# Will this change to a Trainium2 kernel pass its check?

The kernel runs 3 model parts in a row (unet, rnnt, qwen05) on the 8 cores of one Trainium2 chip. It is written with Tile and Bass and kept as a source tree under src/, which a build step joins into one file. The check builds it, runs it in the instruction-level simulator with the race detector on, and compares the outputs with a reference. The source before the change passes.

## The change

~~~diff
--- a/src/common/attend.py
+++ b/src/common/attend.py
@@ -18,7 +18,27 @@
     def fillers(bank, count):
         for _ in range(count):
             nc.tensor.matmul(bank, lhsT=k.c.ident[:], rhs=fill[0][:, 0:512], start=True, stop=True)
+    def shape(n):
+        it, ps, rows = items[n], scores[n % len(scores)], items[n].q.shape[1]
+        return it, ps, rows, it.shape, soft[0:rows, n, :], ps[0:rows, 0 : it.shape[0], 0 : it.shape[1]]
+    def score(n):
+        it, ps, rows, (_, width), _, _ = shape(n)
+        for x, (b, first, keys) in enumerate(it.keys):
+            more = it.masked and x == len(it.keys) - 1
+            mm = nc.tensor.matmul(ps[0:rows, b, first : first + keys.shape[1]], lhsT=it.q, rhs=keys, start=True, stop=not more)
+        if it.masked:
+            mm = nc.tensor.matmul(ps[:, 0, width - 128 : width], lhsT=k.c.ident[:], rhs=mask, start=False, stop=True)
+        scored[n] = s.pe.up(mm)
+    ahead = min(total, len(scores))
+    for n in range(ahead):
+        score(n)
     for step in range(total + lag + 1):
+        n = step
+        if n < total:
+            _, _, _, _, w, view = shape(n)
+            s.dve.wait(s.pe, scored[n])
+            peaks[n] = s.dve.up(nc.vector.tensor_reduce(out=w[:, 0:1], in_=view, axis=AX.XY, op=ALU.max, negate=True))
+        beside(s, step, False)
         n = step - lag
         if 0 <= n < total:
             it, bank, rows = items[n], banks(turns[n % 2]), items[n].q.shape[1]
@@ -36,20 +56,11 @@
             copied[n] = line, line.up(copy(pt[n % 2][:, 0 : tiles * rows], turn.view(bank, 128, tiles * rows)))
             if fill:
                 fillers(scores[n % len(scores)][:, 0, :], fill[1])
+            if n + ahead < total:
+                score(n + ahead)
         n = step
         if n < total:
-            it, ps, rows = items[n], scores[n % len(scores)], items[n].q.shape[1]
-            (count, width), w = it.shape, soft[0:rows, n, :]
-            view = ps[0:rows, 0:count, 0:width]
-            for x, (b, first, keys) in enumerate(it.keys):
-                more = it.masked and x == len(it.keys) - 1
-                mm = nc.tensor.matmul(ps[0:rows, b, first : first + keys.shape[1]], lhsT=it.q, rhs=keys, start=True, stop=not more)
-            if it.masked:
-                mm = nc.tensor.matmul(ps[:, 0, width - 128 : width], lhsT=k.c.ident[:], rhs=mask, start=False, stop=True)
-            scored[n] = s.pe.up(mm)
-            s.dve.wait(s.pe, scored[n])
-            peaks[n] = s.dve.up(nc.vector.tensor_reduce(out=w[:, 0:1], in_=view, axis=AX.XY, op=ALU.max, negate=True))
-            beside(s, step, False)
+            _, _, rows, (count, width), w, view = shape(n)
             s.act.wait(s.dve, peaks[n])
             if n >= len(p):
                 s.act.wait(s.pe, turned[n - len(p)])
--- a/src/common/stream.py
+++ b/src/common/stream.py
@@ -1,7 +1,7 @@
 from typing import NamedTuple
 from src.common.arena import BYTES
 RING = 4
-PIECE = 340_000
+PIECE = 250_000
 class Load(NamedTuple):
     tensor: object
     out: object
--- a/src/qwen05/config.py
+++ b/src/qwen05/config.py
@@ -9,9 +9,9 @@
 HID = 608
 HT = ((0, 128), (128, 128), (256, 128), (384, 128), (512, 96))
 EPS = 1e-6
-FILL = 10
-STEP_FILL = (1, 3)
-WARM = (3, 6, 2, 0)
+FILL = 6
+STEP_FILL = (1, 2)
+WARM = (0, 6, 2, 0)
 ROW, MIX, PART, LANES = 0, 1, 2, 4
 OUT = 8
 FIRST = 640
--- a/src/qwen05/heads.py
+++ b/src/qwen05/heads.py
@@ -33,7 +33,7 @@
                 norm.step(s, steps[step, late])
         scores = [k.arena.pairs[x][:, b : b + 1, :] for x in (0, 3) for b in range(2)]
         fill = (self.w.v[:].rearrange("p t c -> p (t c)"), *cf.STEP_FILL)
-        done = attend.run(k, s, self.items(), p.p, p.pt, h.soft, p.mask[:], scores, (4, 5), (2, 0), 0, 4, lambda n: n > 1, fill, beside)
+        done = attend.run(k, s, self.items(), p.p, p.pt, h.soft, p.mask[:], scores, (4, 5), (2, 0), 0, 3, lambda n: n > 1, fill, beside)
         for t in range(2):
             s.finished(s.dve, done[3 - 2 * t], h.mix[t])
     def send(self):
--- a/src/qwen05/tables.py
+++ b/src/qwen05/tables.py
@@ -26,14 +26,14 @@
         for i in (0, 2):
             s.dve.up(v.tensor_scalar_mul(p.cols[:, i : i + 1], p.cols[:, i : i + 1], 0.125))
 def angles(k, p):
-    nc, v, psum = k.nc, k.nc.vector, k.arena.over(5, 6)
+    nc, v, psum = k.nc, k.nc.vector, k.arena.over(6)
     dve = [*p.angles, *p.angles4, p.cos, p.sin, *psum]
     with order.section(k, pe=[k.c.ident, *p.angles4, *psum], dve=dve) as s:
         for n, (src, wide, out, signs) in enumerate(((p.angles[0], p.angles4[0], p.cos, (1, 1)), (p.angles[1], p.angles4[1], p.sin, (-1, 1)))):
             for b in range(4):
                 count = s.dve.up(v.tensor_scalar_mul(wide[:, :, b, :], src[:], float(signs[b % 2])))
             s.pe.wait(s.dve, count)
-            ps = k.arena.banks(5 + n).bitcast(BF16)
+            ps = k.arena.banks(6 + n).bitcast(BF16)
             for i in range(4):
                 mm = nc.tensor.transpose(ps[:, i * 128 : i * 128 + 128], wide[:, i, :, :].rearrange("p b c -> p (b c)"), k.c.ident[:])
             s.dve.wait(s.pe, s.pe.up(mm))
--- a/src/schedule.py
+++ b/src/schedule.py
@@ -19,27 +19,25 @@
     send, beside = k.stream.send, k.stream.beside
     def in_unet(stage):
         if stage == "conv1":
-            send(unet_load.second(k, u) + [by_sp] + rnnt_load.w_in(k, r, 0, 1))
+            send(unet_load.second(k, u) + [by_sp] + rnnt_load.w_in(k, r, 1, 2))
             beside(values + rnnt_load.first(k, r))
             qwen_tables.fixed(k, q)
         elif stage == "norm3":
             rnnt_layer.prepare(k, r)
         elif stage == "conv2":
-            send(rnnt_load.w_in(k, r, 1, 3))
+            send(rnnt_load.w_in(k, r, 2, 5))
             beside(qwen_load.vectors(k, q))
         elif stage == "heads":
-            send(rnnt_load.second(k, r)[:1] + unet_load.fourth(k, u) + rnnt_load.w_in(k, r, 3, 5))
+            send(unet_load.fourth(k, u) + rnnt_load.second(k, r)[:1])
         elif stage == "residual":
-            k.stream.early = 2
             send(rnnt_load.second(k, r)[1:] + rnnt_load.third(k, r))
-            k.stream.early = 0
     def ahead():
         calls = rnnt_layer.ahead(k, r)
+        qwen_tables.angles(k, q)
         gates.append(k.stream.opened)
         return calls, [r.w_back, r.state0, *k.arena.over(4)]
     def in_qwen(i, stage):
         if stage == "start":
-            qwen_tables.angles(k, q)
             fill.run(k, k.arena.pairs[2], r.w_in, qwen_config.FILL)
         elif i == 0 and stage == "project b":
             send(qwen_load.up(k, w[0], 0))
@@ -55,7 +53,7 @@
         elif i == 1 and stage == "up a":
             send(qwen_load.down(k, w[1], 1))
     with tc.manual_schedule(), k.x.open(u.shared + q.shared):
-        send(unet_load.first(k, u))
+        send(unet_load.first(k, u) + rnnt_load.w_in(k, r, 0, 1))
         beside(unet_load.rows(k, u)[1])
         by_sp, alike, values = unet_load.third(k, u)
         beside(alike)
--- a/src/unet/config.py
+++ b/src/unet/config.py
@@ -6,8 +6,8 @@
 HEAD = 64
 LAST = 512
 MINE = 96
-STEP_FILL = (1, 2)
-FILL = (6, 5, 3)
+STEP_FILL = (1, 1)
+FILL = (2, 3, 2)
 RESID, MIX, ROWS = 10, 5, 3
 SPLIT = (4, 6)
 GAINS = ("g_r1", "b_r1", "b_c1c", "time", "g_r2", "b_r2", "b_c2c", "g_at", "b_at", "b_o")
--- a/src/unet/heads.py
+++ b/src/unet/heads.py
@@ -23,7 +23,7 @@
                 s.pe.wait(s.dve, ready[1])
         s.pe.wait(s.act, q)
         s.pe.wait(s.dve, keys)
-        counts = attend.run(k, s, items(p), p.p, p.pt, p.soft, None, [k.arena.pairs[n] for n in (0, 3, 2)], (2, 3), (2, 3), 448, 3, fill=(p.every[0][0], *cf.STEP_FILL), beside=beside)
+        counts = attend.run(k, s, items(p), p.p, p.pt, p.soft, None, [k.arena.pairs[n] for n in (0, 3, 2)], (2, 3), (2, 3), 448, 2, fill=(p.every[0][0], *cf.STEP_FILL), beside=beside)
         for t in range(6):
             s.finished(s.dve, counts[t], p.mix[t])
     k.x.scatter([(cf.MIX, p.mixes[16 * t : 16 * t + 16, :, :], p.mix[t][:]) for t in range(6)], "R (S s) d -> S s R d")
~~~

## Review

The diff rewrites the loop of src/common/attend.py so that scores are issued ahead of the step that reads them. This look opens the whole file to find which waits guard the overwrite of a scores bank in the old order.

~~~text
$ cat -n src/common/attend.py | sed -n '1,80p'
1	from typing import NamedTuple
2	from concourse import mybir
3	from src.common import matmul
4	from src.common import turn
5	ALU, ACTF, AX = mybir.AluOpType, mybir.ActivationFunctionType, mybir.AxisListType
6	class Item(NamedTuple):
7	    q: object
8	    keys: list
9	    shape: tuple
10	    masked: bool
11	    values: list
12	    bias: object
13	    out: object
14	def run(k, s, items, p, pt, soft, mask, scores, turns, outs, at, lag, by_act=lambda n: n % 3 != 1, fill=None, beside=lambda s, step, late: None):
15	    nc, banks = k.nc, k.arena.banks
16	    total = len(items)
17	    scored, peaks, exps, turned, copied, inverse, mixed, done = ([None] * total for _ in range(8))
18	    def fillers(bank, count):
19	        for _ in range(count):
20	            nc.tensor.matmul(bank, lhsT=k.c.ident[:], rhs=fill[0][:, 0:512], start=True, stop=True)
21	    for step in range(total + lag + 1):
22	        n = step - lag
23	        if 0 <= n < total:
24	            it, bank, rows = items[n], banks(turns[n % 2]), items[n].q.shape[1]
25	            tiles, w = len(it.values), soft[0:rows, n, :]
26	            if n == 0 and fill:
27	                fillers(banks(turns[1]), fill[2])
28	            if n >= 2 and turns == outs:
29	                s.pe.wait(s.dve, done[n - 2])
30	            s.pe.wait(s.act, exps[n])
31	            turned[n] = s.pe.up(turn.blocks(k, bank, [p[n % len(p)][0:rows, r * 128 : r * 128 + 128] for r in range(tiles)], rows))
32	            s.dve.wait(s.act, exps[n])
33	            inverse[n] = s.dve.up(nc.vector.reciprocal(w[:, 2:3], w[:, 1:2]))
34	            line, copy = (s.act, nc.scalar.copy) if by_act(n) else (s.dve, nc.vector.tensor_copy)
35	            line.wait(s.pe, turned[n])
36	            copied[n] = line, line.up(copy(pt[n % 2][:, 0 : tiles * rows], turn.view(bank, 128, tiles * rows)))
37	            if fill:
38	                fillers(scores[n % len(scores)][:, 0, :], fill[1])
39	        n = step
40	        if n < total:
41	            it, ps, rows = items[n], scores[n % len(scores)], items[n].q.shape[1]
42	            (count, width), w = it.shape, soft[0:rows, n, :]
43	            view = ps[0:rows, 0:count, 0:width]
44	            for x, (b, first, keys) in enumerate(it.keys):
45	                more = it.masked and x == len(it.keys) - 1
46	                mm = nc.tensor.matmul(ps[0:rows, b, first : first + keys.shape[1]], lhsT=it.q, rhs=keys, start=True, stop=not more)
47	            if it.masked:
48	                mm = nc.tensor.matmul(ps[:, 0, width - 128 : width], lhsT=k.c.ident[:], rhs=mask, start=False, stop=True)
49	            scored[n] = s.pe.up(mm)
50	            s.dve.wait(s.pe, scored[n])
51	            peaks[n] = s.dve.up(nc.vector.tensor_reduce(out=w[:, 0:1], in_=view, axis=AX.XY, op=ALU.max, negate=True))
52	            beside(s, step, False)
53	            s.act.wait(s.dve, peaks[n])
54	            if n >= len(p):
55	                s.act.wait(s.pe, turned[n - len(p)])
56	            out = p[n % len(p)][0:rows, 0 : width * count].rearrange("p (b c) -> p b c", c=width)
57	            exps[n] = s.act.up(nc.scalar.activation(out=out, in_=view, func=ACTF.Exp, bias=w[:, 0:1], scale=1.0, accum_out=w[:, 1:2]))
58	        beside(s, step, True)
59	        n = step - lag - 1
60	        if n >= 0:
61	            it, rows = items[n], items[n].q.shape[1]
62	            ps, w = banks(outs[n % 2])[0:rows, at : at + 64], soft[0:rows, n, :]
63	            if n >= 2 and turns != outs:
64	                s.pe.wait(s.dve, done[n - 2])
65	            s.pe.wait(*copied[n])
66	            mixed[n] = s.pe.up(matmul.accumulate(k, ps, ((pt[n % 2][:, r * rows : r * rows + rows], v) for r, v in enumerate(it.values))))
67	            s.dve.wait(s.pe, mixed[n])
68	            s.dve.wait(s.dve, inverse[n])
69	            done[n] = s.dve.up(nc.vector.scalar_tensor_tensor(out=it.out, in0=ps, scalar=w[:, 2:3], in1=it.bias, op0=ALU.mult, op1=ALU.add))
70	    return done
~~~

In the old order line 30 makes the tensor engine wait for exps[n] before a later item reuses that scores bank; the new score(n + ahead) stands behind the same wait. Open from the hunk: beside now runs ahead of the transposes, and score ahead of beside's waits. What does beside in src/unet/heads.py issue and wait for, and on which steps?

~~~text
$ cat -n src/unet/heads.py | sed -n '1,60p'
1	from src.common import attend
2	from src.common import order
3	from src.unet import config as cf
4	from src.unet import project
5	def item(p, q, keys, first, out):
6	    halves = [(b, 0, keys[:, b * cf.HALF : (b + 1) * cf.HALF]) for b in range(2)]
7	    return attend.Item(q=q, keys=halves, shape=(2, cf.HALF), masked=False, values=[p.v[:, r, first : first + cf.HEAD] for r in range(6)], bias=p.bv[0 : q.shape[1], first : first + cf.HEAD], out=out)
8	def items(p):
9	    own = [item(p, p.q[:, t * 128 : t * 128 + 128], p.k, 0, p.mix[t][:]) for t in range(6)]
10	    rows = [slice(j * cf.HEAD, (j + 1) * cf.HEAD) for j in range(2)]
11	    return own + [item(p, p.q2[x, :], p.k2[x, :], cf.HEAD * (j + 1), p.last[:, x]) for j, x in enumerate(rows)]
12	def run(k, p):
13	    parts = project.uses(k, p)
14	    parts["pe"] += [p.q, p.k, p.q2, p.k2, p.v, *p.p, *p.pt]
15	    parts["act"] += [p.soft, *p.p, *p.pt]
16	    parts["dve"] += [p.soft, *p.pt, p.last]
17	    with order.section(k, **parts) as s:
18	        q, keys = project.emit(k, s, p)
19	        ready = s.act.n, s.dve.n
20	        def beside(s, step, late):
21	            if late and step == 0:
22	                s.pe.wait(s.act, ready[0])
23	                s.pe.wait(s.dve, ready[1])
24	        s.pe.wait(s.act, q)
25	        s.pe.wait(s.dve, keys)
26	        counts = attend.run(k, s, items(p), p.p, p.pt, p.soft, None, [k.arena.pairs[n] for n in (0, 3, 2)], (2, 3), (2, 3), 448, 3, fill=(p.every[0][0], *cf.STEP_FILL), beside=beside)
27	        for t in range(6):
28	            s.finished(s.dve, counts[t], p.mix[t])
29	    k.x.scatter([(cf.MIX, p.mixes[16 * t : 16 * t + 16, :, :], p.mix[t][:]) for t in range(6)], "R (S s) d -> S s R d")
~~~

Lines 21-23 answer: the tensor engine waits for the scalar and vector counts reached at the end of project (ready) at the late call of step 0. The old loop wrote one scores pair, pair 0, before that wait; the new prologue writes pairs 0, 3 and 2 before it, behind the waits for q and keys in lines 24-25. Which banks does src/unet/project.py use, named by the import, and who reads them after q and keys?

~~~text
$ cat -n src/unet/project.py | sed -n '1,70p'
1	from concourse import bass, mybir
2	from src.common import columns
3	from src.common import matmul
4	from src.unet import config as cf
5	ALU, ACTF = mybir.AluOpType, mybir.ActivationFunctionType
6	TWO = "p (b c) -> p b c"
7	def own_positions(k, s, p, every):
8	    pid = k.nc.gpsimd.partition_id()
9	    for t in range(cf.KT):
10	        src = every[t][:].rearrange("p (n r s) -> p n r s", r=8, s=16)[:, :, bass.ds(pid, 1), :]
11	        s.pool.up(k.nc.gpsimd.tensor_copy(p.mine[:, t, :].rearrange("p (n r s) -> p n r s", r=1, s=16), src))
12	def uses(k, p):
13	    banks, every = k.arena.over(), p.every[0]
14	    return dict(
15	        pe=[p.qrows, k.c.ident, p.wqk, p.wk2, p.wq2, p.wv, p.mine, *every, *banks], act=[*banks, p.q, p.q2, p.k2, p.bq8, p.qcols],
16	        dve=[*banks, p.k, p.v, p.qcols, p.bq8, p.bv], pool=[p.mine, *every])
17	def emit(k, s, p):
18	    nc, v, pairs, every = k.nc, k.nc.vector, k.arena.pairs, p.every[0]
19	    turned = columns.to_columns(k, s, p.qcols[:], [p.qrows[:]], 2)
20	    s.dve.wait(s.dve, turned)
21	    v.tensor_scalar_mul(p.bq8[0:64, 0:1], p.qcols[0:64, 0:1], 0.125)
22	    s.act.wait(s.dve, s.dve.up(v.tensor_scalar_mul(p.bq8[:, 1:2], p.qcols[:, 2:3], 0.125)))
23	    own_positions(k, s, p, every)
24	    for t in range(cf.KT):
25	        for w, pair in ((p.wqk, pairs[0]), (p.wk2, pairs[3])):
26	            for b in range(2):
27	                mm = nc.tensor.matmul(pair[:, b, 0 : cf.HALF], lhsT=w[:, t, :], rhs=every[t][:, b * cf.HALF : (b + 1) * cf.HALF], start=t == 0, stop=t == cf.KT - 1)
28	                if pair is pairs[0] and t == b == 0:
29	                    k.stream.open(mm)
30	            if t == cf.KT - 1:
31	                s.pe.up(mm)
32	    own, both = s.pe.n - 1, s.pe.n
33	    s.act.wait(s.pe, own)
34	    q = s.act.up(nc.scalar.activation(out=p.q[:].rearrange(TWO, b=2), in_=pairs[0][0:64, :, 0 : cf.HALF], func=ACTF.Identity, scale=0.125, bias=p.bq8[0:64, 0:1]))
35	    s.dve.wait(s.pe, own)
36	    keys = s.dve.up(v.tensor_scalar(out=p.k[:].rearrange(TWO, b=2), in0=pairs[0][64:128, :, 0 : cf.HALF], scalar1=p.qcols[64:128, 0:1], scalar2=None, op0=ALU.add))
37	    s.act.wait(s.pe, both)
38	    s.act.up(nc.scalar.activation(out=p.k2[:].rearrange(TWO, b=2), in_=pairs[3][:, :, 0 : cf.HALF], func=ACTF.Identity, scale=1.0, bias=p.qcols[:, 1:2]))
39	    for b in range(3):
40	        ps = k.arena.banks(3 + b)
41	        for r in range(2):
42	            at = (2 * b + r) * 128
43	            mm = matmul.accumulate(k, ps[:, r * 192 : r * 192 + 192], ((every[t][:, at : at + 128], p.wv[:, t, :]) for t in range(cf.KT)))
44	        s.dve.wait(s.pe, s.pe.up(mm))
45	        s.dve.up(v.tensor_copy(p.v[:, 2 * b : 2 * b + 2, :], ps[:, 0 : cf.HALF].rearrange("p (r c) -> p r c", r=2)))
46	    ps = k.arena.banks(2)[:, 0 : cf.MINE]
47	    s.pe.wait(s.pool, s.pool.n)
48	    s.pe.wait(s.dve, turned)
49	    s.act.wait(s.pe, s.pe.up(matmul.accumulate(k, ps, ((p.wq2[:, t, :], p.mine[:, t, :]) for t in range(cf.KT)))))
50	    s.act.up(nc.scalar.activation(out=p.q2[:], in_=ps, func=ACTF.Identity, scale=0.125, bias=p.bq8[:, 1:2]))
51	    return q, keys
~~~

Lines 37-45 answer: the scalar engine reads pairs[3] for k2 after q, and the vector engine copies banks 3 to 5 into v after keys; lines 46-49 give the tensor engine no wait for either. Does wait or up, from the order.section of src/unet/heads.py line 17, add any order beyond the count named?

~~~text
$ cat -n src/common/order.py | sed -n '1,80p'
1	from contextlib import contextmanager
2	class Line:
3	    def __init__(self, tc, engine, name):
4	        self.engine, self.sem, self.n = engine, tc.alloc_semaphore(name), 0
5	    def up(self, inst):
6	        inst.then_inc(self.sem, 1)
7	        self.n += 1
8	        return self.n
9	    def wait(self, other, n):
10	        if n > 0:
11	            self.engine.wait_ge(other.sem, n)
12	    def own(self):
13	        self.wait(self, self.n)
14	class Lines:
15	    def __init__(self, tc):
16	        nc = tc.nc
17	        self.pe, self.act, self.dve = Line(tc, nc.tensor, "pe"), Line(tc, nc.scalar, "act"), Line(tc, nc.vector, "dve")
18	        self.pool = Line(tc, nc.gpsimd, "pool")
19	        self.early = []
20	    def finished(self, line, n, *tensors):
21	        self.early.append((line, n, tensors))
22	def look(k, name, tensors):
23	    nc, t = k.nc, k.c.looks[name]
24	    for out in [t, *tensors]:
25	        at = out[0:1, out.shape[1] - 1 : out.shape[1]] if out is not t else t[0:1, 0:1]
26	        if name == "act":
27	            nc.scalar.copy(at, t[0:1, 4:5])
28	        else:
29	            (nc.vector if name == "dve" else nc.gpsimd).memset(at, 0.0)
30	@contextmanager
31	def section(k, early={}, **uses):
32	    done, lines = {}, k.lines
33	    lines.early = []
34	    for name in uses:
35	        getattr(lines, name).n = 0
36	    with k.tc.tile_critical(done=done):
37	        for name in sorted(set(uses) - {"pe"}) if "pe" in uses else ():
38	            uses[name] = [*uses[name], k.c.looks[name]]
39	            look(k, name, early.get(name, ()))
40	        yield lines
41	        for line, n, tensors in [(getattr(lines, e), getattr(lines, e).n, t) for e, t in uses.items()] + lines.early:
42	            done.setdefault((line.sem, n), []).extend(t[:] for t in tensors)
43	def joined(k, *stages):
44	    uses = {}
45	    for stage in stages:
46	        for line, tensors in stage.uses().items():
47	            uses[line] = uses.get(line, []) + tensors
48	    with section(k, **uses) as s:
49	        for stage in stages:
50	            stage.emit(s)
51	    for stage in stages:
52	        stage.send()
53	class Stage:
54	    def __init__(self, k):
55	        self.k = k
56	    def uses(self):
57	        return {}
58	    def send(self):
59	        pass
60	class Table(Stage):
61	    def __init__(self, k, func):
62	        self.k, self.func = k, func
63	    def emit(self, s):
64	        self.k.table(self.func)
~~~

Lines 37-45 of src/unet/project.py leave late readers on pairs[3] and on banks 3 to 5. This look, from the import of BYTES out of src/common/arena.py in the diff, asks which banks pairs[2] and pairs[3] hold and what over() returns for the changed bank of src/qwen05/tables.py.

~~~text
$ cat -n src/common/arena.py | sed -n '1,70p'
1	from concourse import mybir
2	F32, BF16 = mybir.dt.float32, mybir.dt.bfloat16
3	BYTES = {F32: 4, BF16: 2}
4	BANK = 512
5	KB = 1024
6	SIZE = 207 * KB + 512
7	REGIONS = {
8	    "consts": (0, 1.75),
9	    "tables": (1.75, 11.25),
10	    "unet out": (11.25, 12.5),
11	    "unet weights": (12.5, 27.5),
12	    "rnnt rows": (12.5, 15.25),
13	    "qwen first": (15.25, 22.5),
14	    "rnnt weights": (27.5, 109),
15	    "unet gathers": (54, 62),
16	    "unet convs": (62, 68.5),
17	    "qwen weights 1": (27.5, 70.5),
18	    "qwen half 0": (70.75, 97.75),
19	    "qwen shared": (97.75, 109),
20	    "qwen half 1": (109, 141.5),
21	    "unet work": (109, 145.5),
22	    "rnnt work": (109, 141.5),
23	    "rnnt vectors": (145.5, 151.5),
24	    "rnnt state": (165.5, 166.25),
25	    "rnnt out": (22.5, 27.5),
26	    "unet slots": (151.75, 161.75),
27	    "qwen weights 0": (162, 205),
28	    "zeros": (162, 164),
29	    "unet more": (164, 165.5),
30	    "angles": (205, 207.5),
31	    "qwen slots": (162, 190),
32	}
33	class Arena:
34	    def __init__(self, tc):
35	        self.nc = tc.nc
36	        self.slab = self.nc.alloc_sbuf_tensor("arena", [128, SIZE], mybir.dt.uint8)
37	        self.base = self.nc.sbuf_base - SIZE
38	        sizes = {0: 2, 2: 1, 3: 1, 4: 2, 6: 2}
39	        self.psum = {n: self.nc.alloc_psum_tensor(f"banks{n}", [128, count, BANK], F32) for n, count in sizes.items()}
40	        self.pairs = {n // 2: self.psum[n] for n in (0, 4, 6)}
41	    def banks(self, n):
42	        return self.psum[n][:, 0, :] if n in self.psum else self.psum[n - 1][:, 1, :]
43	    def over(self, *banks):
44	        return [t for n, t in self.psum.items() if not banks or {n, n + t.shape[1] - 1} & set(banks)]
45	    def region(self, name):
46	        return Region(self, *(int(kb * KB) for kb in REGIONS[name]))
47	class Region:
48	    def __init__(self, arena, at, end):
49	        self.arena, self.at, self.end = arena, at, end
50	    def __call__(self, name, shape, dtype):
51	        size = BYTES[dtype]
52	        for n in shape[1:]:
53	            size *= n
54	        at, self.at = self.at, self.at + -(-size // 32) * 32
55	        assert at % 32 == 0 and self.at <= self.end, (name, self.at / KB, self.end / KB)
56	        return self.arena.nc.alloc_sbuf_tensor_at(name, list(shape), dtype, offset=self.arena.base + at)
~~~

In src/common/order.py lines 9-11 wait adds the named count alone, and src/common/arena.py line 40 makes pairs[2] banks 4-5 and pairs[3] banks 6-7, shared with project's late readers. Still open from the diff: w_in moves to the first send, residual loses early, angles moves. Which loads and sections surround those sends in src/schedule.py?

~~~text
$ cat -n src/schedule.py | sed -n '1,80p'
1	from src.common import fill
2	from src.common.kernel import Kernel
3	from src.qwen05 import config as qwen_config
4	from src.qwen05 import layer as qwen_layer
5	from src.qwen05 import load as qwen_load
6	from src.qwen05 import norm as qwen_norm
7	from src.qwen05 import plan as qwen_plan
8	from src.qwen05 import tables as qwen_tables
9	from src.rnnt import layer as rnnt_layer
10	from src.rnnt import load as rnnt_load
11	from src.rnnt import plan as rnnt_plan
12	from src.unet import layer as unet_layer
13	from src.unet import load as unet_load
14	from src.unet import plan as unet_plan
15	def run(tc, ins, outs):
16	    k = Kernel(tc, ins, outs)
17	    u, r, q = unet_plan.Plan(k), rnnt_plan.Plan(k), qwen_plan.Plan(k)
18	    w = [qwen_plan.Weights(k, i) for i in range(2)]
19	    send, beside = k.stream.send, k.stream.beside
20	    def in_unet(stage):
21	        if stage == "conv1":
22	            send(unet_load.second(k, u) + [by_sp] + rnnt_load.w_in(k, r, 0, 1))
23	            beside(values + rnnt_load.first(k, r))
24	            qwen_tables.fixed(k, q)
25	        elif stage == "norm3":
26	            rnnt_layer.prepare(k, r)
27	        elif stage == "conv2":
28	            send(rnnt_load.w_in(k, r, 1, 3))
29	            beside(qwen_load.vectors(k, q))
30	        elif stage == "heads":
31	            send(rnnt_load.second(k, r)[:1] + unet_load.fourth(k, u) + rnnt_load.w_in(k, r, 3, 5))
32	        elif stage == "residual":
33	            k.stream.early = 2
34	            send(rnnt_load.second(k, r)[1:] + rnnt_load.third(k, r))
35	            k.stream.early = 0
36	    def ahead():
37	        calls = rnnt_layer.ahead(k, r)
38	        gates.append(k.stream.opened)
39	        return calls, [r.w_back, r.state0, *k.arena.over(4)]
40	    def in_qwen(i, stage):
41	        if stage == "start":
42	            qwen_tables.angles(k, q)
43	            fill.run(k, k.arena.pairs[2], r.w_in, qwen_config.FILL)
44	        elif i == 0 and stage == "project b":
45	            send(qwen_load.up(k, w[0], 0))
46	        elif i == 0 and stage == "up a":
47	            send(qwen_load.down(k, w[0], 0) + qwen_load.projections(k, w[1], 1))
48	        elif i == 0 and stage == "up b":
49	            send(qwen_load.gate(k, w[1], 1))
50	        elif i == 1 and stage == "project a":
51	            send(qwen_load.mixed(k, w[1], 1, 0) + qwen_load.mixed(k, w[1], 1, 1))
52	        elif i == 1 and stage == "project b":
53	            send(qwen_load.up(k, w[1], 1))
54	            k.rows(1, enumerate(q.out1))
55	        elif i == 1 and stage == "up a":
56	            send(qwen_load.down(k, w[1], 1))
57	    with tc.manual_schedule(), k.x.open(u.shared + q.shared):
58	        send(unet_load.first(k, u))
59	        beside(unet_load.rows(k, u)[1])
60	        by_sp, alike, values = unet_load.third(k, u)
61	        beside(alike)
62	        k.table("Silu")
63	        gates = []
64	        unet_layer.run(k, u, in_unet, ahead)
65	        send(qwen_load.mixed(k, w[0], 0, 0) + qwen_load.mixed(k, w[0], 0, 1), gates * 2)
66	        k.table("Sigmoid")
67	        gates = rnnt_layer.steps(k, r, u.y, u.yrows, u.yout)
68	        unet_layer.send(k, u)
69	        send(qwen_load.gate(k, w[0], 0, 0, 3) + rnnt_load.fourth(k, r) + qwen_load.projections(k, w[0], 0) + qwen_load.gate(k, w[0], 0, 3), gates)
70	        k.table("Exp")
71	        qwen_tables.vectors(k, q)
72	        rnnt_layer.mlp(k, r, u.yrows)
73	        k.x.arrive(hold=True)
74	        k.store(0, u.slots, range(6))
75	        qwen_norm.first(k, q, r.yrows, r)
76	        qwen_layer.run(k, q, w, in_qwen)
77	        k.behind_sends()
78	        for h in q.halves:
79	            k.rows(2, zip(h.tiles, h.slots), k.nc.scalar if h.g else None)
~~~

Lines 22, 28 and 31 show three w_in sends, lines 33-35 the early setting, and line 42 shows angles inside the qwen start. Whether reordered loads block or overlap is still open. This look, from PIECE and early in the diff, asks how send in src/common/stream.py gates a load and which tiles or counts it waits for.

~~~text
$ cat -n src/common/stream.py | sed -n '1,80p'
1	from typing import NamedTuple
2	from src.common.arena import BYTES
3	RING = 4
4	PIECE = 340_000
5	class Load(NamedTuple):
6	    tensor: object
7	    out: object
8	    source: object
9	def whole(tensor, source):
10	    return Load(tensor, tensor[:], source)
11	def size(load):
12	    n = BYTES[load.tensor.dtype]
13	    for x in load.out.shape:
14	        n *= x
15	    return n
16	def pieces(load):
17	    n, count = load.out.shape[1], -(-size(load) // PIECE)
18	    step = -(-n // count)
19	    return [Load(load.tensor, load.out[:, x : min(x + step, n)], load.source[:, x : min(x + step, n)]) for x in range(0, n, step)]
20	class Stream:
21	    def __init__(self, k):
22	        self.tc, self.queue = k.tc, k.nc.sync
23	        self.ring = [k.tc.alloc_semaphore(f"load{i}") for i in range(RING)]
24	        self.gate, self.opened, self.turn = k.tc.alloc_semaphore("gate"), 0, 0
25	        self.early = 0
26	        self.other, self.batches = k.nc.scalar, 0
27	    def open(self, inst):
28	        inst.then_inc(self.gate, 1)
29	        self.opened += 1
30	        return self.opened
31	    def send(self, groups, gates=()):
32	        gates, parts = [*gates] + [self.opened + self.early] * (len(groups) - len(gates)), []
33	        for gate, group in zip(gates, groups):
34	            if sum(size(load) for load in group) <= PIECE:
35	                parts.append((gate, group))
36	            else:
37	                parts += [(gate, [piece]) for load in group for piece in pieces(load)]
38	        done, counts, passed = {}, {}, 0
39	        with self.tc.tile_critical(done=done):
40	            for gate, group in parts:
41	                if gate > passed:
42	                    self.queue.wait_ge(self.gate, gate)
43	                    passed = gate
44	                sem = self.ring[self.turn % RING]
45	                self.turn += 1
46	                if counts.get(sem):
47	                    self.queue.wait_ge(sem, counts[sem])
48	                for load in group:
49	                    self.queue.dma_start(out=load.out, in_=load.source).then_inc(sem, 16)
50	                counts[sem] = counts.get(sem, 0) + 16 * len(group)
51	                done[(sem, counts[sem])] = [t[:] for t in {load.tensor.name: load.tensor for load in group}.values()]
52	    def beside(self, loads):
53	        tensors = {load.tensor.name: load.tensor for load in loads}.values()
54	        landed = self.tc.alloc_semaphore(f"load_act{self.batches}")
55	        self.batches += 1
56	        with self.tc.tile_critical(done={(landed, 16 * len(loads)): [t[:] for t in tensors]}):
57	            if self.opened + self.early:
58	                self.other.wait_ge(self.gate, self.opened + self.early)
59	            for load in loads:
60	                self.other.dma_start(out=load.out, in_=load.source).then_inc(landed, 16)
~~~

In src/common/stream.py line 32 takes the gates passed to send and otherwise the count already opened plus early; lines 41-47 wait for that gate and for earlier loads of the same send on the ring semaphore. PIECE decides whether a group is split and into how many parts, and so also the ring turns. Still open is whether w_in(k, r, 0, 1), now in the first send, lies on memory that the unet still uses. Where is w_in placed and sliced, and where are the unet gathers and convs tensors placed?

~~~text
$ grep -rnE 'w_in|region\("(rnnt weights|unet gathers|unet convs|angles)|angles\(|ahead\(|stream\.open|attend\.run' src
src/qwen05/down.py:23:                    k.stream.open(mm)
src/qwen05/tables.py:28:def angles(k, p):
src/qwen05/project.py:28:                    k.stream.open(mm)
src/qwen05/plan.py:44:        put = k.arena.region("angles")
src/qwen05/heads.py:36:        done = attend.run(k, s, self.items(), p.p, p.pt, h.soft, p.mask[:], scores, (4, 5), (2, 0), 0, 4, lambda n: n > 1, fill, beside)
src/schedule.py:22:            send(unet_load.second(k, u) + [by_sp] + rnnt_load.w_in(k, r, 0, 1))
src/schedule.py:28:            send(rnnt_load.w_in(k, r, 1, 3))
src/schedule.py:31:            send(rnnt_load.second(k, r)[:1] + unet_load.fourth(k, u) + rnnt_load.w_in(k, r, 3, 5))
src/schedule.py:36:    def ahead():
src/schedule.py:37:        calls = rnnt_layer.ahead(k, r)
src/schedule.py:38:        gates.append(k.stream.opened)
src/schedule.py:42:            qwen_tables.angles(k, q)
src/schedule.py:43:            fill.run(k, k.arena.pairs[2], r.w_in, qwen_config.FILL)
src/common/matmul.py:6:            k.stream.open(last)
src/rnnt/first.py:21:def ahead(k, p, count):
src/rnnt/first.py:23:        k.stream.open(lstm.seed(k, p))
src/rnnt/lstm.py:33:            yield lambda i=i, m=m, t=t: add(k, gates(k, g)[:, i, :], p.w_in[:, t, m * 128 : m * 128 + 128], x[:, t, 0 : cf.ROWS])
src/rnnt/lstm.py:38:    with order.section(k, pe=[p.w_in, x, p.w_back, p.trail, *psum], act=[*work, *psum], dve=dve) as s:
src/rnnt/lstm.py:44:                    opened.append(k.stream.open(last))
src/rnnt/lstm.py:57:                                opened.append(k.stream.open(last))
src/rnnt/layer.py:9:def ahead(k, p):
src/rnnt/layer.py:10:    return first.ahead(k, p, cf.AHEAD)
src/rnnt/layer.py:18:    for uses in (project.uses(k, p), up.uses(k, p), down.uses(k, p), dict(pe=[p.w_in])):
src/rnnt/layer.py:23:        fill.emit(k, k.arena.banks(6), p.w_in, cf.FILL)
src/rnnt/plan.py:6:        put = k.arena.region("rnnt weights")
src/rnnt/plan.py:7:        self.w_in, self.w_back = put("r_win", [128, 5, 2560], BF16), put("r_wback", [128, 5, 2560], BF16)
src/rnnt/load.py:6:def w_in(k, p, lo, hi):
src/rnnt/load.py:7:    return [matrix(p.w_in, k.group("rnnt_")["w_in"])[lo:hi]]
src/unet/layer.py:22:    leave.run(k, p, *ahead())
src/unet/project.py:29:                    k.stream.open(mm)
src/unet/plan.py:11:        put = k.arena.region("unet convs")
src/unet/plan.py:23:        gathers = (put, k.arena.region("unet gathers"))
src/unet/conv.py:16:            k.stream.open(mm)
src/unet/heads.py:26:        counts = attend.run(k, s, items(p), p.p, p.pt, p.soft, None, [k.arena.pairs[n] for n in (0, 3, 2)], (2, 3), (2, 3), 448, 3, fill=(p.every[0][0], *cf.STEP_FILL), beside=beside)
~~~

src/rnnt/plan.py lines 6-7 answer in part: r_win takes 25 KB from 27.5 KB, so ends at 52.5 KB, below the gathers at 54 KB and convs at 62 KB. Still open is angles, moved into ahead at src/unet/layer.py line 22. Where does src/qwen05/plan.py, near line 44, place angles, angles4, cos and sin, and can unet tiles lie there?

~~~text
$ cat -n src/qwen05/plan.py | sed -n '20,75p'
20	        self.sq, self.norm = put(name("sq"), [128, cf.WIDE], BF16), put(name("norm"), [128, 4], F32)
21	        self.ht = first(name("ht"), [128, 8, cf.KT, cf.ROWS], BF16)
22	        self.raw = [put(name(f"raw{i}"), [128, cf.HALF], BF16) for i in range(2)]
23	        self.t1 = [put(name(f"t1{i}"), [128, cf.HALF], BF16) for i in range(2)]
24	        self.t2 = [put(name(f"t2{i}"), [128, cf.HALF], BF16) for i in range(2)]
25	        self.q, self.k = put(name("q"), [128, cf.HALF], BF16), put(name("k"), [128, cf.HALF], BF16)
26	        self.vt, self.v = put(name("vt"), [128, cf.HALF], BF16), put(name("v"), [128, 2, 128], BF16)
27	        self.soft = put(name("soft"), [128, 4, 4], F32)
28	        self.mix = [put(name(f"mix{t}"), [128, 128], BF16) for t in range(2)]
29	        self.mixes, self.mixt = shared(name("mixes"), [cf.ROWS, 8, 128], BF16), put(name("mixt"), [128, 7, cf.ROWS], BF16)
30	        self.hid = put(name("hid"), [128, 5, cf.HALF], BF16)
31	        self.part = [put(name(f"part{t}"), [128, cf.C], BF16) for t in range(2)]
32	        self.parts = [shared(name(f"parts{t}"), [128, cf.C], BF16) for t in range(2)]
33	        self.slots = [slots(name(f"slots{t}"), [128, cf.C], BF16) for t in range(2)]
34	        self.shared = [self.ht, self.mixes, *self.parts, *self.slots]
35	class Plan:
36	    def __init__(self, k):
37	        put = k.arena.region("tables")
38	        self.mask, self.perm = put("q_mask", [128, 128], BF16), put("q_perm", [128, 128], BF16)
39	        self.same, self.fold = put("q_same", [128, 16], F32), put("q_fold", [128, 2, cf.ROWS], BF16)
40	        self.cos, self.sin = put("q_cos", [128, cf.T], BF16), put("q_sin", [128, cf.T], BF16)
41	        self.bv = put("q_bv", [128, 2, 128], BF16)
42	        self.rows, self.cols = put("q_rows", [4 + 4 * cf.KT, 128], BF16), put("q_cols", [128, 4 + 4 * cf.KT], F32)
43	        self.gains = self.cols[:, 4:].rearrange("p (n t) -> p n t", t=cf.KT)
44	        put = k.arena.region("angles")
45	        self.angles = [put(f"q_angle{i}", [128, 4, 32], BF16) for i in range(2)]
46	        self.angles4 = [put(f"q_angle4{i}", [128, 4, 4, 32], BF16) for i in range(2)]
47	        places = [k.arena.region(f"qwen half {g}") for g in range(2)]
48	        put = places[1]
49	        self.p = [put(f"q_p{i}", [128, 512], BF16) for i in range(4)]
50	        self.pt = [put(f"q_pt{i}", [128, 512], BF16) for i in range(2)]
51	        self.sg = [put(f"q_sg{i}", [128, cf.HALF], F32) for i in range(2)]
52	        others = [k.arena.region(f"qwen {name}") for name in ("first", "shared", "slots")]
53	        out = k.arena.region("rnnt out")
54	        self.halves = [Half(k, place, *others, g) for g, place in enumerate(places)]
55	        self.out1 = [out(f"q_out1{t}", [128, cf.FIRST], BF16) for t in range(4)]
56	        self.shared = [*self.out1, *(t for h in self.halves for t in h.shared)]
~~~

The same hunk of src/schedule.py calls angles while leave.run of src/unet/layer.py line 22 is being given its arguments, and the heads send sits in in_unet. This look asks where project, heads and ahead stand in src/unet/layer.py, and whether any section is open when angles runs.

~~~text
$ cat -n src/unet/layer.py | sed -n '1,40p'
1	from src.unet import enter
2	from src.unet import heads
3	from src.unet import leave
4	from src.unet import norms
5	def run(k, p, during, ahead):
6	    pairs = k.arena.pairs
7	    enter.run(k, p)
8	    norms.first(k, p)
9	    def beside(stage):
10	        k.stream.early = 1
11	        during(stage)
12	        k.stream.early = 0
13	    beside("conv1")
14	    norms.second(k, p, pairs[0])
15	    beside("conv2")
16	    norms.third(k, p, pairs[3], lambda: during("norm3"))
17	    k.table("Exp")
18	    heads.run(k, p)
19	    during("heads")
20	    leave.residual(k, p)
21	    during("residual")
22	    leave.run(k, p, *ahead())
23	def send(k, p):
24	    leave.send(k, p)
~~~

The diff also cuts lag to 3 in src/qwen05/heads.py, whose outs are banks 2 and 0 while scores use pairs 0 and 3. This look asks how many items run there and what beside issues on the early and late calls, now that the early call also comes on steps past the last item.

~~~text
$ cat -n src/qwen05/heads.py | sed -n '1,45p'
1	from src.common import attend
2	from src.common import order
3	from src.qwen05 import config as cf
4	class Heads(order.Stage):
5	    def __init__(self, k, p, h, w, norm=None, behind=False):
6	        self.k, self.p, self.h, self.w, self.norm, self.behind = k, p, h, w, norm, behind
7	    def items(self):
8	        p, h, out = self.p, self.h, []
9	        for n in range(4):
10	            j, t = n % 2, h.tiles[1 - n // 2]
11	            rows, own = slice(j * cf.HEAD, (j + 1) * cf.HEAD), 128 * (t % 2 + 1)
12	            keys = [(0, cf.HALF * f.g, f.k[rows, :]) for f in p.halves[: h.g]] + [(0, cf.HALF * h.g, h.k[rows, 0:own])]
13	            values = [p.halves[r // 2].v[:, r % 2, rows] for r in range(t + 1)]
14	            q = h.q[rows, t % 2 * 128 : t % 2 * 128 + 128]
15	            out.append(attend.Item(q=q, keys=keys, shape=(1, 128 * (t + 1)), masked=True, values=values, bias=p.bv[:, self.w.layer, rows], out=h.mix[t % 2][:, rows]))
16	        return out
17	    def uses(self):
18	        k, p, h = self.k, self.p, self.h
19	        psum, known = k.arena.over(0, 2, 4, 6), [x for f in p.halves[: h.g + 1] for x in (f.k, f.v)]
20	        parts = dict(pe=[h.q, self.w.v, *known, p.mask, k.c.ident, *p.p, *p.pt, *psum], act=[*psum, h.soft, *p.p, *p.pt], dve=[*psum, h.soft, *p.pt, p.bv])
21	        for line, tensors in (self.norm.uses() if self.norm else {}).items():
22	            parts[line] = parts.get(line, []) + tensors
23	        return parts
24	    def emit(self, s):
25	        k, p, h, norm = self.k, self.p, self.h, self.norm
26	        for line, n in h.ready if self.behind else ():
27	            s.pe.wait(line, n)
28	        steps = {(0, False): 1, (1, True): 2} if norm else {}
29	        if norm:
30	            norm.step(s, 0)
31	        def beside(s, step, late):
32	            if (step, late) in steps:
33	                norm.step(s, steps[step, late])
34	        scores = [k.arena.pairs[x][:, b : b + 1, :] for x in (0, 3) for b in range(2)]
35	        fill = (self.w.v[:].rearrange("p t c -> p (t c)"), *cf.STEP_FILL)
36	        done = attend.run(k, s, self.items(), p.p, p.pt, h.soft, p.mask[:], scores, (4, 5), (2, 0), 0, 4, lambda n: n > 1, fill, beside)
37	        for t in range(2):
38	            s.finished(s.dve, done[3 - 2 * t], h.mix[t])
39	    def send(self):
40	        k, h = self.k, self.h
41	        if self.norm:
42	            self.norm.send()
43	        k.x.scatter([(h.lane + cf.MIX, h.mixes[16 * t : 16 * t + 16, :, :], h.mix[t][:]) for t in (1, 0)], "R (S s) d -> S s R d")
~~~

src/unet/project.py lines 38 and 45 and the prologue of score leave two accesses to pairs[3] and pairs[2] with no wait between them. This look asks how the race detector of the library decides that two accesses are ordered: by semaphore waits and engine order, or by simulated time.

~~~text
$ grep -rnE 'race_detect|RaceDetect|happens.before|vector.clock' lib/concourse
(library or docs, not printed)
~~~

The lib/concourse grep did not settle the detector's rule; that it follows semaphore waits is likely. src/unet/layer.py line 22 calls ahead before leave.run starts, and src/qwen05/heads.py line 9 gives four items for four scores banks. angles lies at 205 KB, above the other listed regions. Does the race on pairs[2] and pairs[3] decide the check?

## Verdict

1. The change issues score for len(scores) items before the loop. In src/unet/heads.py those are pairs 0, 3 and 2.
2. Before, score(0) wrote pair 0 alone, behind q and keys. The late beside of step 0 (lines 21-23) then made the tensor engine wait for ready, hence for project's last readers, before score(1) and score(2).
3. Now score(1) and score(2) stand before that wait. src/unet/project.py line 38 reads pairs[3] on the scalar engine one increment after q; line 45 reads banks 3, 4 and 5 on the vector engine after keys. src/common/arena.py line 40 makes pairs[2] banks 4-5. The tensor engine's waits at lines 47-48, q and keys cover neither reader, and wait in src/common/order.py adds nothing. Two write-after-read hazards should fire.
4. Later reuse closes: score(n + ahead) follows the exps[n] wait, and lag 2 below 3 pairs, 3 below 4 banks, sets scored before use.
5. qwen heads: mixed[1] in bank 0 follows the exps[0] wait. norm.step's banks were not read; open.
6. r_win ends at 52.5 KB, below the gathers; angles has its own region and bank pair 6-7. The loads' gates without early, the piece split and the banks of leave.run were not followed to the end; open, with less weight.
7. The risk that weighs most is step 3: data race.

Forecast: data race.

## The check

~~~text
tile_stack_unet_rnnt_qwen05.py: 47 modules, 1637 lines
E   concourse.bass_interp.WorkerRaceCondition: Worker process crashed during simulation: 1 (exit code 1), 2 (exit code 1), 3 (exit code 1), 4 (exit code 1), 5 (exit code 1), 6 (exit code 1), 7 (exit code 1), 8 (exit code 1)
E   Worker 1 raised bass_rust.PsumBankConflict: PSUM bank conflict (core 0): PE WRITE(banks6) and the earlier Activation READ(banks6) both use PSUM bank 6, partitions 0-31, and nothing orders them: the earlier instruction is Activation instruction #50 and engine PE is only synchronized with Activation instructions through #49. Two engines may not access one 2048-byte PSUM bank within the same 32-partition quadrant at the same time, reads included and whether or not their bytes overlap (here partitions 0-127 on Activation and 0-127 on PE): the bank is one single-ported RAM per partition and the hardware does not arbitrate. On trn2 the NEFF runs to completion and NRT reports TRAINIUM_NC_ERROR_TYPE_PSUM_COLLISION (NRT_EXEC_COMPLETED_WITH_ERR, code 1004), a colliding read can return corrupted data and a colliding Activation or DVE write is mostly dropped; measured for every pairing of a PE write, an Activation read or write and a DVE read or write in one block, clean across quadrants and across banks. Order the two with a semaphore wait, or put them on different banks. (neuron-cc's sched
E   Prior Instruction I-789 : ACT Activation wait:S[pe]>=21 out=[dt.bfloat16@timed_kernel/u_k2_159_set:[[768, 128], [1, 768]]] in=[dt.float32@banks6_set:[[1024, 128], [512, 2], [1, 384]], dt.float32@timed_kernel/u_qcols_135_set+1:[[3, 128], [1, 1]], 1, 0] func=ActivationFunctionType.Identity  update:S[act]++1 layer=timed_kernel
E   Current Instruction I-839 :  PE Matmult out=[dt.float32@banks6_set:[[1024, 128], [1, 384]]] in=[dt.bfloat16@timed_kernel/u_k_157_set:[[768, 64], [1, 384]], dt.bfloat16@timed_kernel/u_q_156_set+128:[[768, 64], [1, 128]]] start_tensor_calc=True stop_tensor_calc=True tile_size=(64, 128) tile_position=(0, 0)  layer=timed_kernel
E   Prior READ AP: PhysicalAccessPattern(ap=[[1024, 128], [512, 2], [1, 384]], offset=0, dtype=dt.float32, dynamic_ap_info=None, memref='banks6', memsetref='banks6_set', shape_register=None, bass_ap=None)
E   Current WRITE AP: PhysicalAccessPattern(ap=[[1024, 128], [1, 384]], offset=0, dtype=dt.float32, dynamic_ap_info=None, memref='banks6', memsetref='banks6_set', shape_register=None, bass_ap=None)
E   Prior Instruction Traceback:
E     File "test_sim_stack_unet_rnnt_qwen05.py", line 1161, in test_tile_stack_unet_rnnt_qwen05
E       _rtest()
E     File "test_sim_stack_unet_rnnt_qwen05.py", line 867, in test_tile_stack_unet_rnnt_qwen05
E       _ret = tile_stack_unet_rnnt_qwen05_kernel(tc, ins, outs)
E     File "src/main.py:6, in tile_stack_unet_rnnt_qwen05_kernel
E       schedule__run(tc, ins, outs)
E     File "src/schedule.py:62, in schedule__run
E       unet_layer__run(k, u, in_unet, ahead)
E     File "src/unet/layer.py:18, in unet_layer__run
E       unet_heads__run(k, p)
E     File "src/unet/heads.py:18, in unet_heads__run
E       q, keys = unet_project__emit(k, s, p)
E     File "src/unet/project.py:38, in unet_project__emit
E       s.act.up(nc.scalar.activation(out=p.k2[:].rearrange(unet_project__TWO, b=2), in_=pairs[3][:, :, 0 : unet_config__HALF], func=unet_project__ACTF.Identity, scale=1.0, bias=p.qcols[:, 1:2]))
E   Current Instruction Traceback:
E     File "test_sim_stack_unet_rnnt_qwen05.py", line 1161, in test_tile_stack_unet_rnnt_qwen05
E       _rtest()
E     File "test_sim_stack_unet_rnnt_qwen05.py", line 867, in test_tile_stack_unet_rnnt_qwen05
E       _ret = tile_stack_unet_rnnt_qwen05_kernel(tc, ins, outs)
E     File "src/main.py:6, in tile_stack_unet_rnnt_qwen05_kernel
E       schedule__run(tc, ins, outs)
E     File "src/schedule.py:62, in schedule__run
E       unet_layer__run(k, u, in_unet, ahead)
E     File "src/unet/layer.py:18, in unet_layer__run
E       unet_heads__run(k, p)
E     File "src/unet/heads.py:26, in unet_heads__run
E       counts = common_attend__run(k, s, unet_heads__items(p), p.p, p.pt, p.soft, None, [k.arena.pairs[n] for n in (0, 3, 2)], (2, 3), (2, 3), 448, 2, fill=(p.every[0][0], *unet_config__STEP_FILL), beside=beside)
E     File "src/common/attend.py:34, in common_attend__run
E       score(n)
E     File "src/common/attend.py:28, in score
E       mm = nc.tensor.matmul(ps[0:rows, b, first : first + keys.shape[1]], lhsT=it.q, rhs=keys, start=True, stop=not more)
E   (The other workers' errors are in this exception's `raised`, and on stderr.)
1 failed
~~~

## Finding the cause

The message names bank 6: the matmul of score(1) against the k2 activation of src/unet/project.py line 38, as the trace had it. A cure can put the ready waits right after score(0), through beside. The banks of norm.step in the qwen heads stayed open. Who defines step, and which banks, calls of beside and lines of norm does src/qwen05 use?

~~~text
$ grep -rnE 'def step|banks\(|pairs\[|over\(|norm\.step|beside|behind|ready' src/qwen05
src/qwen05/down.py:8:        k, h, psum = self.k, self.h, [self.k.arena.pairs[n] for n in PAIRS]
src/qwen05/down.py:15:            ps = k.arena.pairs[PAIRS[i]]
src/qwen05/norm.py:11:        k, h, psum = self.k, self.h, self.k.arena.over(self.bank)
src/qwen05/norm.py:13:    def step(self, s, step):
src/qwen05/norm.py:34:            ps = self.k.arena.banks(self.bank)
src/qwen05/norm.py:45:    psum = k.arena.over(2)
src/qwen05/norm.py:46:    pe = [rows, work.scaled, k.c.ident, *psum, *k.arena.over(cf.X)]
src/qwen05/norm.py:60:        s.dve.wait(s.pe, s.pe.up(turn.blocks(k, k.arena.banks(2), [work.scaled[:, t * 128 : t * 128 + 128] for t in range(cf.FIRST // 128)], 64)))
src/qwen05/norm.py:61:        ps = turn.view(k.arena.banks(2), 128, cf.FIRST // 2).rearrange("p (k s) -> p k s", s=64)
src/qwen05/layer.py:18:            fill.run(k, k.arena.pairs[0], w.v, count)
src/qwen05/layer.py:21:            joined(k, Project(k, p, a, w), Heads(k, p, a, w, behind=True))
src/qwen05/tables.py:23:    v, psum = k.nc.vector, k.arena.over(7)
src/qwen05/tables.py:29:    nc, v, psum = k.nc, k.nc.vector, k.arena.over(6)
src/qwen05/tables.py:36:            ps = k.arena.banks(6 + n).bitcast(BF16)
src/qwen05/project.py:17:        pe = [w.q, w.k, w.v, h.ht, h.vt, p.perm, k.c.ident, *h.raw, *k.arena.over(2, 4, 6)]
src/qwen05/project.py:18:        return dict(pe=pe, act=[*h.raw, p.cols, h.vt, h.v, *k.arena.over(2, 6)], dve=[*k.arena.over(4), *rope])
src/qwen05/project.py:22:        qk, swapped, vt = pairs[3], pairs[2], k.arena.banks(2)
src/qwen05/project.py:53:        h.ready = [(s.dve, s.dve.n), (s.act, s.act.up(nc.scalar.copy(h.v[:].rearrange("p r c -> p (r c)"), turned)))]
src/qwen05/plan.py:15:        [self.bank], at = k.arena.over(cf.X), 2 * cf.ROWS * g
src/qwen05/plan.py:17:        self.both, self.x = k.arena.banks(cf.X)[self.span, 0 : cf.WIDE], [k.arena.banks(cf.X)[x, 0 : cf.WIDE] for x in self.rows]
src/qwen05/mixed.py:9:        k, h, psum = self.k, self.h, self.k.arena.over(BANK)
src/qwen05/mixed.py:12:        k, h, n, turned = self.k, self.h, cf.ROWS, self.k.arena.banks(BANK)
src/qwen05/up.py:13:        pairs = [k.arena.pairs[n] for n in set(PAIRS[self.tiles])]
src/qwen05/up.py:22:            (lo, n), ps, sg = cf.HT[at], k.arena.pairs[PAIRS[at]], p.sg[at % 2]
src/qwen05/up.py:24:                norm.step(s, 0)
src/qwen05/up.py:30:                    norm.step(s, 2)
src/qwen05/up.py:36:                norm.step(s, 1)
src/qwen05/heads.py:5:    def __init__(self, k, p, h, w, norm=None, behind=False):
src/qwen05/heads.py:6:        self.k, self.p, self.h, self.w, self.norm, self.behind = k, p, h, w, norm, behind
src/qwen05/heads.py:19:        psum, known = k.arena.over(0, 2, 4, 6), [x for f in p.halves[: h.g + 1] for x in (f.k, f.v)]
src/qwen05/heads.py:26:        for line, n in h.ready if self.behind else ():
src/qwen05/heads.py:30:            norm.step(s, 0)
src/qwen05/heads.py:31:        def beside(s, step, late):
src/qwen05/heads.py:33:                norm.step(s, steps[step, late])
src/qwen05/heads.py:34:        scores = [k.arena.pairs[x][:, b : b + 1, :] for x in (0, 3) for b in range(2)]
src/qwen05/heads.py:36:        done = attend.run(k, s, self.items(), p.p, p.pt, h.soft, p.mask[:], scores, (4, 5), (2, 0), 0, 3, lambda n: n > 1, fill, beside)
~~~

In src/qwen05/heads.py norm.step(s, 0) comes before attend.run, hence before the prologue's scores; steps 1 and 2 come after them, through beside. This look, from the norm.step calls printed in that file, asks what step writes on the tensor engine and which banks and waits it uses.

~~~text
$ cat -n src/qwen05/norm.py | sed -n '1,80p'
1	from concourse import mybir
2	from src.common import order
3	from src.common import roots
4	from src.common import turn
5	from src.qwen05 import config as cf
6	ALU, ACTF = mybir.AluOpType, mybir.ActivationFunctionType
7	class Norm:
8	    def __init__(self, k, p, h, gain, bank):
9	        self.k, self.p, self.h, self.gain, self.bank = k, p, h, gain, bank
10	    def uses(self):
11	        k, h, psum = self.k, self.h, self.k.arena.over(self.bank)
12	        return dict(pe=[h.h, k.c.ident, *psum], act=[h.bank, h.sq, h.norm, h.h], dve=[h.bank, h.norm, h.h, self.p.cols, *psum], pool=[h.norm, k.c.neg_half])
13	    def step(self, s, step):
14	        v, h, n = self.k.nc.vector, self.h, self.h.norm
15	        if step == 0:
16	            s.act.wait(s.pe, s.pe.n)
17	            s.dve.wait(s.act, s.act.up(self.k.nc.scalar.activation(
18	                out=h.sq[h.span, :], in_=h.both, func=ACTF.Square, scale=cf.C**-0.5, accum_out=n[h.span, 0:1])))
19	            for b in range(2):
20	                s.dve.up(v.tensor_copy(n[h.rows[b], 1:2], n[h.rows[1 - b], 0:1]))
21	            s.dve.own()
22	            s.pool.wait(s.dve, s.dve.up(v.tensor_scalar(
23	                out=n[h.span, 2:3], in0=n[h.span, 0:1], scalar1=n[h.span, 1:2], scalar2=cf.EPS, op0=ALU.add, op1=ALU.add)))
24	            self.rooted = roots.inverse(self.k, s, n[h.span, 3:4], n[h.span, 2:3], h.span.start)
25	        elif step == 1:
26	            s.dve.wait(s.pool, self.rooted)
27	            s.act.wait(s.pool, self.rooted)
28	            scale = [n[rows, 3:4] for rows in h.rows]
29	            self.scaled = [(s.dve, s.dve.up(v.tensor_scalar_mul(h.h[:, 0 : cf.WIDE], h.x[0], scale[0])))]
30	            self.scaled.append((s.act, s.act.up(self.k.nc.scalar.activation(out=h.h[:, cf.WIDE :], in_=h.x[1], func=ACTF.Copy, scale=scale[1]))))
31	        elif step == 2:
32	            for line, count in self.scaled:
33	                s.pe.wait(line, count)
34	            ps = self.k.arena.banks(self.bank)
35	            s.dve.wait(s.pe, s.pe.up(turn.blocks(self.k, ps, [h.h[:, t * 128 : t * 128 + 128] for t in range(cf.KT)], cf.ROWS)))
36	            ps = turn.view(ps, 128, cf.KT * cf.ROWS).rearrange("p (k s) -> p k s", s=cf.ROWS)
37	            gain = self.p.gains[:, self.gain, :].unsqueeze(2).broadcast_to([128, cf.KT, cf.ROWS])
38	            s.finished(s.dve, s.dve.up(v.tensor_tensor(out=h.cols[:], in0=ps, in1=gain, op=ALU.mult)), h.cols)
39	    def send(self):
40	        send(self.k, self.h)
41	def send(k, h, hold=False):
42	    k.x.gather([(h.lane + cf.ROW, h.ht[:].rearrange("p r k s -> p r (k s)"), h.cols[:].rearrange("p k s -> p (k s)"))], "R p f -> S p R f", hold)
43	def first(k, p, rows, work):
44	    nc, v, n, twice = k.nc, k.nc.vector, work.w, slice(0, cf.C - cf.FIRST)
45	    psum = k.arena.over(2)
46	    pe = [rows, work.scaled, k.c.ident, *psum, *k.arena.over(cf.X)]
47	    with order.section(k, dict(pool=[n]), act=[rows, work.sq, n], pe=pe, dve=[rows, work.sq, work.scaled, n, p.cols, *psum], pool=[n, k.c.neg_half]) as s:
48	        s.act.up(nc.scalar.activation(out=work.sq[:, twice.stop :], in_=rows[:, twice.stop :], func=ACTF.Square, scale=cf.C**-0.5, accum_out=n[:, 0:1]))
49	        s.dve.up(v.scalar_tensor_tensor(out=work.sq[:, twice], in0=rows[:, twice], scalar=2.0 / cf.C, in1=rows[:, twice], op0=ALU.mult, op1=ALU.mult, accum_out=n[:, 1:2]))
50	        s.dve.wait(s.act, s.act.n)
51	        s.dve.own()
52	        s.pool.wait(s.dve, s.dve.up(v.tensor_scalar(out=n[:, 2:3], in0=n[:, 0:1], scalar1=n[:, 1:2], scalar2=cf.EPS, op0=ALU.add, op1=ALU.add)))
53	        for h in p.halves:
54	            mine = k.c.ident[0:64, 32 * h.g : 32 * h.g + 32]
55	            for b, at, part in ((0, 0, slice(0, cf.WIDE)), (1, 0, slice(cf.WIDE, cf.FIRST)), (1, cf.FIRST - cf.WIDE, twice)):
56	                out = h.x[b][:, at : at + part.stop - part.start]
57	                s.pe.up(nc.tensor.matmul(out, lhsT=mine, rhs=rows[:, part], start=at == 0, stop=True, skip_group_check=True))
58	        s.dve.wait(s.pool, roots.inverse(k, s, n[:, 3:4], n[:, 2:3]))
59	        s.pe.wait(s.dve, s.dve.up(v.tensor_scalar_mul(work.scaled[:], rows[:], n[:, 3:4])))
60	        s.dve.wait(s.pe, s.pe.up(turn.blocks(k, k.arena.banks(2), [work.scaled[:, t * 128 : t * 128 + 128] for t in range(cf.FIRST // 128)], 64)))
61	        ps = turn.view(k.arena.banks(2), 128, cf.FIRST // 2).rearrange("p (k s) -> p k s", s=64)
62	        for h in p.halves:
63	            for lo, hi in ((0, 5), (5, 7)):
64	                gain = p.gains[:, 0, lo:hi].unsqueeze(2).broadcast_to([128, hi - lo, cf.ROWS])
65	                done = s.dve.up(v.tensor_tensor(out=h.cols[:, lo:hi, :], in0=ps[:, 0 : hi - lo, 32 * h.g : 32 * h.g + 32], in1=gain, op=ALU.mult))
66	            s.finished(s.dve, done, h.cols)
67	    for h in p.halves:
68	        send(k, h, hold=h.g == 1)
69	    k.x.gather([(cf.OUT, p.out1[t][:], rows[16 * t : 16 * t + 16, :]) for t in range(4)], "R s c -> S (R s) c")
~~~

The prologue of the changed src/common/attend.py may have to be patched. Which lines of that file hold the prologue and the calls of beside after the change?

~~~text
$ cat -n src/common/attend.py | sed -n '14,82p'
14	def run(k, s, items, p, pt, soft, mask, scores, turns, outs, at, lag, by_act=lambda n: n % 3 != 1, fill=None, beside=lambda s, step, late: None):
15	    nc, banks = k.nc, k.arena.banks
16	    total = len(items)
17	    scored, peaks, exps, turned, copied, inverse, mixed, done = ([None] * total for _ in range(8))
18	    def fillers(bank, count):
19	        for _ in range(count):
20	            nc.tensor.matmul(bank, lhsT=k.c.ident[:], rhs=fill[0][:, 0:512], start=True, stop=True)
21	    def shape(n):
22	        it, ps, rows = items[n], scores[n % len(scores)], items[n].q.shape[1]
23	        return it, ps, rows, it.shape, soft[0:rows, n, :], ps[0:rows, 0 : it.shape[0], 0 : it.shape[1]]
24	    def score(n):
25	        it, ps, rows, (_, width), _, _ = shape(n)
26	        for x, (b, first, keys) in enumerate(it.keys):
27	            more = it.masked and x == len(it.keys) - 1
28	            mm = nc.tensor.matmul(ps[0:rows, b, first : first + keys.shape[1]], lhsT=it.q, rhs=keys, start=True, stop=not more)
29	        if it.masked:
30	            mm = nc.tensor.matmul(ps[:, 0, width - 128 : width], lhsT=k.c.ident[:], rhs=mask, start=False, stop=True)
31	        scored[n] = s.pe.up(mm)
32	    ahead = min(total, len(scores))
33	    for n in range(ahead):
34	        score(n)
35	    for step in range(total + lag + 1):
36	        n = step
37	        if n < total:
38	            _, _, _, _, w, view = shape(n)
39	            s.dve.wait(s.pe, scored[n])
40	            peaks[n] = s.dve.up(nc.vector.tensor_reduce(out=w[:, 0:1], in_=view, axis=AX.XY, op=ALU.max, negate=True))
41	        beside(s, step, False)
42	        n = step - lag
43	        if 0 <= n < total:
44	            it, bank, rows = items[n], banks(turns[n % 2]), items[n].q.shape[1]
45	            tiles, w = len(it.values), soft[0:rows, n, :]
46	            if n == 0 and fill:
47	                fillers(banks(turns[1]), fill[2])
48	            if n >= 2 and turns == outs:
49	                s.pe.wait(s.dve, done[n - 2])
50	            s.pe.wait(s.act, exps[n])
51	            turned[n] = s.pe.up(turn.blocks(k, bank, [p[n % len(p)][0:rows, r * 128 : r * 128 + 128] for r in range(tiles)], rows))
52	            s.dve.wait(s.act, exps[n])
53	            inverse[n] = s.dve.up(nc.vector.reciprocal(w[:, 2:3], w[:, 1:2]))
54	            line, copy = (s.act, nc.scalar.copy) if by_act(n) else (s.dve, nc.vector.tensor_copy)
55	            line.wait(s.pe, turned[n])
56	            copied[n] = line, line.up(copy(pt[n % 2][:, 0 : tiles * rows], turn.view(bank, 128, tiles * rows)))
57	            if fill:
58	                fillers(scores[n % len(scores)][:, 0, :], fill[1])
59	            if n + ahead < total:
60	                score(n + ahead)
61	        n = step
62	        if n < total:
63	            _, _, rows, (count, width), w, view = shape(n)
64	            s.act.wait(s.dve, peaks[n])
65	            if n >= len(p):
66	                s.act.wait(s.pe, turned[n - len(p)])
67	            out = p[n % len(p)][0:rows, 0 : width * count].rearrange("p (b c) -> p b c", c=width)
68	            exps[n] = s.act.up(nc.scalar.activation(out=out, in_=view, func=ACTF.Exp, bias=w[:, 0:1], scale=1.0, accum_out=w[:, 1:2]))
69	        beside(s, step, True)
70	        n = step - lag - 1
71	        if n >= 0:
72	            it, rows = items[n], items[n].q.shape[1]
73	            ps, w = banks(outs[n % 2])[0:rows, at : at + 64], soft[0:rows, n, :]
74	            if n >= 2 and turns != outs:
75	                s.pe.wait(s.dve, done[n - 2])
76	            s.pe.wait(*copied[n])
77	            mixed[n] = s.pe.up(matmul.accumulate(k, ps, ((pt[n % 2][:, r * rows : r * rows + rows], v) for r, v in enumerate(it.values))))
78	            s.dve.wait(s.pe, mixed[n])
79	            s.dve.wait(s.dve, inverse[n])
80	            done[n] = s.dve.up(nc.vector.scalar_tensor_tensor(out=it.out, in0=ps, scalar=w[:, 2:3], in1=it.bias, op0=ALU.mult, op1=ALU.add))
81	    return done
~~~

The prologue of the qwen heads writes the banks of pairs 0 and 3 before the early call of step 0, behind h.ready when behind is set. This look, from h.ready in src/qwen05/heads.py line 26, asks which banks src/qwen05/project.py leaves being read and which waits its end gives the tensor engine.

~~~text
$ cat -n src/qwen05/project.py | sed -n '1,80p'
1	from concourse import mybir
2	from src.common import matmul
3	from src.common import order
4	from src.common.arena import BF16
5	from src.qwen05 import config as cf
6	ACTF = mybir.ActivationFunctionType
7	def by_core(t):
8	    return t.rearrange("p (r i s) -> p r i s", r=8, i=2)
9	def by_token(t):
10	    return t.rearrange("p (i r s) -> p r i s", i=2, r=8)
11	class Project(order.Stage):
12	    def __init__(self, k, p, h, w):
13	        self.k, self.p, self.h, self.w = k, p, h, w
14	    def uses(self):
15	        k, p, h, w = self.k, self.p, self.h, self.w
16	        rope = [*h.raw, *h.t1, *h.t2, h.q, h.k, p.cos, p.sin]
17	        pe = [w.q, w.k, w.v, h.ht, h.vt, p.perm, k.c.ident, *h.raw, *k.arena.over(2, 4, 6)]
18	        return dict(pe=pe, act=[*h.raw, p.cols, h.vt, h.v, *k.arena.over(2, 6)], dve=[*k.arena.over(4), *rope])
19	    def emit(self, s):
20	        k, p, h, w = self.k, self.p, self.h, self.w
21	        nc, v, pairs, at = k.nc, k.nc.vector, k.arena.pairs, slice(h.g * cf.HALF, (h.g + 1) * cf.HALF)
22	        qk, swapped, vt = pairs[3], pairs[2], k.arena.banks(2)
23	        turned = vt.bitcast(BF16)[:, 2 * cf.HALF : 3 * cf.HALF]
24	        def product(out, wt, tiles=range(cf.KT), gate=False):
25	            for t in tiles:
26	                mm = nc.tensor.matmul(out, lhsT=wt[:, t, :], rhs=h.ht[:, :, t, :], start=t == 0, stop=t == cf.KT - 1)
27	                if gate and t == 0:
28	                    k.stream.open(mm)
29	            return mm
30	        def swap(j):
31	            s.pe.wait(s.act, raw[j])
32	            s.dve.wait(s.pe, s.pe.up(nc.tensor.matmul(swapped[:, j, 0 : cf.HALF], lhsT=p.perm[:], rhs=h.raw[j][:], start=True, stop=True)))
33	            s.dve.wait(s.dve, s.dve.up(v.tensor_mul(h.t2[j][:], swapped[:, j, 0 : cf.HALF], p.sin[:, at])))
34	            s.dve.up(v.tensor_add(by_token((h.k if j else h.q)[:]), by_core(h.t1[j][:]), by_core(h.t2[j][:])))
35	        raw = []
36	        for j, wt in enumerate((w.q, w.k)):
37	            ps = qk[:, j, 0 : cf.HALF]
38	            s.act.wait(s.pe, s.pe.up(product(ps, wt, gate=j == 0)))
39	            bias = p.cols[:, 2 * w.layer + j : 2 * w.layer + j + 1]
40	            raw.append(s.act.up(nc.scalar.activation(out=h.raw[j][:], in_=ps, func=ACTF.Identity, scale=1.0 if j else 0.125, bias=bias)))
41	            s.dve.wait(s.act, raw[j])
42	            s.dve.up(v.tensor_mul(h.t1[j][:], h.raw[j][:], p.cos[:, at]))
43	            if j == 0:
44	                continue
45	            swap(0)
46	            product(vt[:, 0 : cf.HALF], w.v, range(4))
47	            swap(1)
48	        s.act.wait(s.pe, s.pe.up(product(vt[:, 0 : cf.HALF], w.v, range(4, cf.KT))))
49	        s.pe.wait(s.act, s.act.up(nc.scalar.copy(by_token(h.vt[:]), by_core(vt[:, 0 : cf.HALF]))))
50	        for r in range(2):
51	            mm = nc.tensor.transpose(turned[:, r * 128 : r * 128 + 128], h.vt[:, r * 128 : r * 128 + 128], k.c.ident[:])
52	        s.act.wait(s.pe, s.pe.up(mm))
53	        h.ready = [(s.dve, s.dve.n), (s.act, s.act.up(nc.scalar.copy(h.v[:].rearrange("p r c -> p (r c)"), turned)))]
~~~

src/qwen05/project.py line 53 with heads line 26 answers: with behind set, the scores follow the last reads of banks 2, 4-5 and 6-7. src/qwen05/norm.py lines 34-35 turn into self.bank, not yet known. Which bank does src/qwen05/layer.py give the norm of the heads, and which stage is joined ahead of it?

~~~text
$ cat -n src/qwen05/layer.py | sed -n '1,60p'
1	from src.common import fill
2	from src.common.order import Table, joined
3	from src.qwen05 import config as cf
4	from src.qwen05.down import Down
5	from src.qwen05.fold import Fold
6	from src.qwen05.heads import Heads
7	from src.qwen05.mixed import Mixed
8	from src.qwen05.norm import Norm
9	from src.qwen05.project import Project
10	from src.qwen05.up import Up
11	FIRST, LAST = slice(0, 3), slice(3, 5)
12	BANK = 2
13	def run(k, p, weights, during):
14	    a, b = p.halves
15	    during(0, "start")
16	    def warm(w, count):
17	        if count:
18	            fill.run(k, k.arena.pairs[0], w.v, count)
19	    for i, w in enumerate(weights):
20	        if i == 0:
21	            joined(k, Project(k, p, a, w), Heads(k, p, a, w, behind=True))
22	            during(i, "project a")
23	        else:
24	            warm(w, cf.WARM[0])
25	            joined(k, Project(k, p, a, w))
26	            during(i, "project a")
27	            joined(k, Fold(k, p, b), Heads(k, p, a, w, Norm(k, p, b, 2, BANK)))
28	            warm(w, cf.WARM[1])
29	        joined(k, Project(k, p, b, w))
30	        during(i, "project b")
31	        joined(k, Mixed(k, a, w), Heads(k, p, b, w, Norm(k, p, a, 2 * i + 1, BANK)))
32	        k.table("Silu")
33	        warm(w, cf.WARM[2])
34	        joined(k, Up(k, p, a, w, FIRST))
35	        during(i, "up a")
36	        joined(k, Mixed(k, b, w), Up(k, p, a, w, LAST, Norm(k, p, b, 2 * i + 1, BANK)), Down(k, a, w))
37	        warm(w, cf.WARM[3])
38	        joined(k, Up(k, p, b, w, FIRST))
39	        during(i, "up b")
40	        joined(k, Fold(k, p, a, last=i == 1), Up(k, p, b, w, LAST, None if i else Norm(k, p, a, 2, BANK)), Table(k, "Exp"), Down(k, b, w))
41	    for t in range(2):
42	        joined(k, Fold(k, p, b, last=True, tiles=(t,)))
~~~

Layer lines 27 and 31 join Fold or Mixed ahead of the heads, with norm in BANK, set to 2 at line 12, outside the scores pairs. Open is whether Mixed or Fold leaves banks 0, 1, 6 or 7 in use. Which bank and waits does src/qwen05/mixed.py have?

~~~text
$ grep -rnE . src/qwen05/mixed.py
1:from src.common import order
2:from src.common import turn
3:from src.qwen05 import config as cf
4:BANK = 1
5:class Mixed(order.Stage):
6:    def __init__(self, k, h, w):
7:        self.k, self.h, self.w = k, h, w
8:    def uses(self):
9:        k, h, psum = self.k, self.h, self.k.arena.over(BANK)
10:        return dict(pe=[h.mixes, h.mixt, self.w.o, k.c.ident, *psum, h.bank], dve=[*psum, h.mixt])
11:    def emit(self, s):
12:        k, h, n, turned = self.k, self.h, cf.ROWS, self.k.arena.banks(BANK)
13:        s.dve.wait(s.pe, s.pe.up(turn.blocks(k, turned, [h.mixes[:, r, :] for r in range(cf.HEADS)], n)))
14:        s.pe.wait(s.dve, s.dve.up(k.nc.vector.tensor_copy(h.mixt[:].rearrange("p r t -> p (r t)"), turn.view(turned, 128, n * cf.HEADS))))
15:        for r in range(cf.HEADS):
16:            for b in range(2):
17:                w = self.w.o[:, r, b * cf.WIDE : (b + 1) * cf.WIDE]
18:                mm = k.nc.tensor.matmul(h.x[b], lhsT=h.mixt[:, r, :], rhs=w, start=False, stop=True, skip_group_check=True)
19:        s.pe.up(mm)
~~~

Fold is joined ahead of the heads at src/qwen05/layer.py line 27, and the scores now come before the norm's early call. This look asks the same of Fold: which banks does src/qwen05/fold.py write, and who reads them after?

~~~text
$ grep -rnE . src/qwen05/fold.py
1:from src.common import order
2:from src.qwen05 import config as cf
3:class Fold(order.Stage):
4:    def __init__(self, k, p, h, last=False, tiles=(0, 1)):
5:        self.k, self.p, self.h, self.last, self.tiles = k, p, h, last, tiles
6:        self.rows = h.h if 0 in tiles else h.h2
7:    def uses(self):
8:        h = self.h
9:        return dict(pe=[self.p.fold, *(h.parts[i] for i in self.tiles), h.bank]) | (dict(dve=[h.bank], act=[h.bank]) if self.last else {})
10:    def emit(self, s):
11:        k, h = self.k, self.h
12:        cols = [slice(b * cf.WIDE, (b + 1) * cf.WIDE) for b in range(2)]
13:        for i in self.tiles:
14:            for b in range(2):
15:                mm = k.nc.tensor.matmul(h.x[b], lhsT=self.p.fold[:, i, :], rhs=h.parts[i][:, cols[b]], start=False, stop=True, skip_group_check=True)
16:        s.pe.up(mm)
17:        if self.last:
18:            for b, (line, copy) in enumerate(((s.dve, k.nc.vector.tensor_copy), (s.act, k.nc.scalar.copy))):
19:                line.wait(s.pe, s.pe.n)
20:                s.finished(line, line.up(copy(self.rows[:, cols[b]], h.x[b])), self.rows)
21:    def send(self):
22:        h = self.h
23:        if self.last:
24:            for i in self.tiles:
25:                self.k.x.gather([(h.lane + (cf.ROW, cf.MIX)[i], h.slots[i][:], self.rows[16 * i : 16 * i + 16, :])], "R s c -> S (R s) c")
~~~

src/qwen05/mixed.py line 14 answers for Mixed: the tensor engine waits for the copy out of bank 1 before its later products; src/qwen05/fold.py lines 13-20 use only the banks of h.x. The qwen prologue thus needs no new wait on these lines. Does a ready wait between score(0) and score(1) in the unet heads end the conflict?

The message names bank 6: Activation instruction 50, the k2 activation of src/unet/project.py line 38, reads pairs[3], and the matmul of score(1) writes it while the tensor engine is synchronized with Activation through 49, the q activation. src/unet/heads.py lines 21-25 wait for q and keys before attend.run and for ready only at beside(s, 0, True). The old loop issued score(0) alone before that call. The new prologue, src/common/attend.py lines 33-34, issues score(0), score(1) and score(2) before it, into pairs 0, 3 and 2. The reads of banks 4 and 5 on the vector engine at line 45 of project are equally uncovered for score(2). The cure calls beside after each prologue score, with step -1 after score(0), and the unet waits for ready there.

~~~diff
--- a/src/common/attend.py
+++ b/src/common/attend.py
@@ -32,6 +32,7 @@
     ahead = min(total, len(scores))
     for n in range(ahead):
         score(n)
+        beside(s, -1 - n, False)
     for step in range(total + lag + 1):
         n = step
         if n < total:
--- a/src/unet/heads.py
+++ b/src/unet/heads.py
@@ -18,7 +18,7 @@
         q, keys = project.emit(k, s, p)
         ready = s.act.n, s.dve.n
         def beside(s, step, late):
-            if late and step == 0:
+            if step == -1:
                 s.pe.wait(s.act, ready[0])
                 s.pe.wait(s.dve, ready[1])
         s.pe.wait(s.act, q)
~~~

The bank conflicts on pairs 3 and 2 should go, since score(1) and score(2) now follow the ready waits while score(0) keeps its early place. The qwen heads ignore negative steps. The check likely passes; the moved loads and the lower gates remain the least followed part.

~~~text
tile_stack_unet_rnnt_qwen05.py: 47 modules, 1638 lines
Relative error of output 0 in the simulator: 2.669e-03
Relative error of output 1 in the simulator: 3.640e-03
Relative error of output 2 in the simulator: 4.242e-03
1 passed
~~~

The fix was run again with one part left out at a time (lines of the changed kernel):
- src/common/attend.py:35: needed; without it: E   concourse.bass_interp.WorkerRaceCondition: Worker process crashed during simulation: 1 (exit code 1), 2 (exit code 1), 3 (exit code 1), 4 (exit code 1), 5 (exit code 1), 6 (exit code 1), 7 (exit c
- src/unet/heads.py:21: needed; without it: E   concourse.bass_interp.WorkerRaceCondition: Worker process crashed during simulation: 1 (exit code 1), 2 (exit code 1), 3 (exit code 1), 4 (exit code 1), 5 (exit code 1), 6 (exit code 1), 7 (exit c

## Why

At src/unet/project.py line 38 the scalar engine reads pairs[3] for p.k2, one increment after q. The changed src/common/attend.py wrote score(1) into pairs[3] from its prologue, behind the waits for q and keys; the ready waits of src/unet/heads.py came later, at the late beside call of step 0. The check reported PsumBankConflict on bank 6: that read was Activation instruction 50, and PE was synchronized through 49. With the ready waits moved between score(0) and score(1) the check passed; with either edited line left out it ended in WorkerRaceCondition. The like exposure of pairs[2], read at line 45, was not isolated by the runs.

In these runs score(1) into pairs[3] failed with no ready wait before it and held with the ready waits before it, the order that the old loop also had.

Read before the verdict: src/common/attend.py:1-80, src/unet/heads.py:1-60, src/unet/project.py:1-70, src/common/order.py:1-80, src/common/arena.py:1-70, src/schedule.py:1-80, src/common/stream.py:1-80, src/qwen05/plan.py:20-75, src/unet/layer.py:1-40, src/qwen05/heads.py:1-45.
